# Will this change to a Trainium2 kernel pass its check?

The kernel runs 3 model parts in a row (falcon3, mt5d, qwen306) on the 8 cores of one Trainium2 chip. It is written with Tile and Bass and kept as a source tree under src/, which a build step joins into one file. The check builds it, runs it in the instruction-level simulator with the race detector on, and compares the outputs with a reference. The source before the change passes.

## The change

~~~diff
--- a/src/mt5d/cross.py
+++ b/src/mt5d/cross.py
@@ -74,6 +74,7 @@
     product = lambda i, tiles, n: out.product(k, out.side_by_side(k.bank[BANKS[i]], n, PARTS[i][0][0]), w, mix, tiles, 24 * PARTS[i][1], n, first=False)
     k.P.wait(*p.w_in["wo"], *p.w_in["wcq"])
     full = [k.P.up(product(u, PARTS[u][0], 144)) for u in range(3)]
+    p.mix_arrived = full[0]
     h_in, kept, sq = [], [], []
     for u in range(3):
         h_in.append(stream(k, u, full[u]))
@@ -85,7 +86,7 @@
     product(3, (0, 1, 2), 48)
     k.P.wait(h_in[2])
     q_in = k.P.up(q(k, 0, k.bank[6], (4, 5)))
-    full = k.P.up(product(3, (3, 4, 5), 48))
+    p.wo_free = full = k.P.up(product(3, (3, 4, 5), 48))
     sq.append(squares(k, 2, h_in[2]))
     k.A.wait(q_in)
     q_in = k.A.up(k.act.activation(p.qk[:, 0, 0:128], k.bank[6][:, 0:128], ACT.Copy, scale=SCALE))
--- a/src/qwen306/qkv.py
+++ b/src/qwen306/qkv.py
@@ -5,7 +5,8 @@
 def take_x(k, A):
     p = k.q
     b = k.bank[A]
-    k.V.wait(added(k, b[:, 0:96], lambda s: k.m.next_in[:, s, :]))
+    p.x_arrived = added(k, b[:, 0:96], lambda s: k.m.next_in[:, s, :])
+    k.V.wait(p.x_arrived)
     k.dve.tensor_copy(p.x0[:, 0:6, :], b[:, 0:96].rearrange("p (i n) -> p i n", i=6))
     p.x_in = k.V.up(k.dve.tensor_copy(p.x0[:, 6:8, :], b[:, 0:32].rearrange("p (i n) -> p i n", i=2)))
     p.norm.begin(p.x0[:], "qwen306_g_a", p.x_in, p.h)
--- a/src/schedule.py
+++ b/src/schedule.py
@@ -41,7 +41,7 @@
     for t in range(2):
         with Section(k):
             if t == 0:
-                k.w.hold_sent(p.mix[0])
+                k.w.hold_sent(p.mix[1])
                 load.gate_up(k, 0, "up", 0, 1)
             wo.run(k, t)
         wo.send(k, t)
@@ -52,7 +52,7 @@
     wo.send_squares(k)
     wo.send_residual(k)
     with Section(k):
-        k.w.hold_sent(p.x1g[0])
+        k.w.hold_sent(p.x1g[1])
         k.w.depth = 4
         load.gate_up(k, 0, "up", 1, 2)
         load.gate_up(k, 1)
@@ -65,6 +65,7 @@
         down.first(k)
         down.product(k, (4, 5))
         m_load.self_attention(k, lambda i: load.down(k, 1, 4, ((0,), (1,), (2, 3))[i]))
+        load.down(k, 2, 4)
     down.send(k)
 def mt5d(k):
     p = k.m
@@ -80,20 +81,13 @@
     with Section(k):
         k.w.hold(p.norm.factors(k.bank[5]))
         m_load.cross_attention(k)
+        m_load.head_rows(k, "co")
         down.product(k, (9,))
     qkv.send_factors(k)
     with Section(k):
         down.product(k, (7, 10))
     with Section(k):
         m_attention.run(k)
-        k.w.hold(p.mix_in)
-        m_load.head_rows(k, "co")
-        q_load.keys(k, 0, 4)
-        m_load.paired(k, "gate", "w_gate")
-        m_load.paired(k, "up", "w_up")
-        load.down(k, 2, 4)
-        q_load.keys(k, 4, 8)
-        m_load.plain(k, "down", "w_down")
     m_attention.send(k)
     down.send_rest(k, 0, 160)
     with Section(k):
@@ -107,9 +101,15 @@
         q_qkv.gains(k)
     with Section(k):
         cross.run(k)
-        k.w.hold(*out.parts(k, "wco", (0, 1, 2, 5)))
+        k.w.hold(p.mix_arrived)
+        q_load.keys(k, 0, 4)
+        m_load.paired(k, "gate", "w_gate")
+        m_load.paired(k, "up", "w_up")
+        m_load.plain(k, "down", "w_down")
+        q_load.keys(k, 4, 8)
+        k.w.hold(p.wo_free)
         q_load.front(k, "q")
-        q_load.front(k, "kv")
+        out.parts(k, "wco", (0, 1, 2, 5))
     out.send(k)
     with Section(k):
         k.turner.run(k, 7, (4, 6, 7))
@@ -121,16 +121,14 @@
     qkv.send(k, p.h)
     with Section(k):
         k.w.hold(p.norm.factors(k.bank[6]))
-        q_load.values(k, 0, 2)
+        q_load.front(k, "kv")
         tables(k, GELU)
         down.product(k, (14, 15))
     qkv.send_factors(k)
     with Section(k):
         k.turner.run(k, 6, (4, 5, 7))
     with Section(k):
-        k.w.hold(m_ffn.run(k))
-        q_load.values(k, 2, 8)
-        q_load.rest(k)
+        m_ffn.run(k)
     m_ffn.send_next(k)
     out.send(k)
 def qwen306(k):
@@ -141,6 +139,9 @@
     down.send_rest(k, 160, 368)
     with Section(k):
         q_qkv.take_x(k, 4)
+        k.w.hold(p.x_arrived)
+        q_load.values(k, 0, 8)
+        q_load.rest(k)
         warm(k, 7, 4)
         q_qkv.run(k, 4, 5, 6, 3)
         warm(k, 7, 5)
~~~

## Review

This look opens src/schedule.py to see the order of sections, holds and weight loads around the lines that the change moves.

~~~text
$ cat -n src/schedule.py | sed -n '1,80p'
1	from src.common.consts import Consts
2	from src.common.exchange import Exchange
3	from src.common.kernel import Kernel
4	from src.common.lines import Section
5	from src.common.norms import Columns
6	from src.common.warm import warm
7	from src.falcon3 import attention, down, ffn, front, load, plan, reduce, wo
8	from src.mt5d import attention as m_attention, config as m_config, cross, ffn as m_ffn, load as m_load, memory, out, plan as m_plan, qkv, reduce as m_reduce
9	from src.qwen306 import attention as q_attention, cache, config as q_config, ffn as q_ffn, load as q_load, plan as q_plan, qkv as q_qkv
10	LN_EXP, SILU, GELU = "natural_log_exp_and_others", "silu_and_others", "gelu_apprx_tanh_and_others"
11	def tables(k, name):
12	    k.act.preload_act_table_set(name)
13	def falcon3(k):
14	    p = k.f
15	    with Section(k):
16	        tables(k, LN_EXP)
17	        k.w.depth = 6
18	        load.x(k)
19	        k.c.make(k)
20	        load.gain(k)
21	        load.turn_rows(k)
22	        k.c.load(k)
23	        k.rank = k.pool.partition_id()
24	        load.own_x(k)
25	        k.c.load_core(k)
26	        load.qkv(k)
27	        k.sp_rank = k.sp.partition_id()
28	        k.head = k.sp_rank % m_config.ACTIVE
29	        load.wo(k)
30	        load.gate_up(k, 0, "gate")
31	        k.c.make_rest(k)
32	        front.run(k)
33	    attention.send(k, 0)
34	    with Section(k):
35	        attention.second(k)
36	    attention.send(k, 1)
37	    with Section(k):
38	        k.c.turn_cols(k, k.bank[6])
39	        front.own_x(k)
40	        warm(k, 4, 11)
41	    for t in range(2):
42	        with Section(k):
43	            if t == 0:
44	                k.w.hold_sent(p.mix[0])
45	                load.gate_up(k, 0, "up", 0, 1)
46	            wo.run(k, t)
47	        wo.send(k, t)
48	    with Section(k):
49	        wo.squares(k)
50	        wo.residual(k)
51	        warm(k, 4, 14)
52	    wo.send_squares(k)
53	    wo.send_residual(k)
54	    with Section(k):
55	        k.w.hold_sent(p.x1g[0])
56	        k.w.depth = 4
57	        load.gate_up(k, 0, "up", 1, 2)
58	        load.gate_up(k, 1)
59	        ffn.start(k)
60	        for group in (2, 3):
61	            load.gate_up(k, group)
62	        load.down(k, 0, 4)
63	        k.w.depth = 6
64	        ffn.finish(k, lambda: tables(k, SILU))
65	        down.first(k)
66	        down.product(k, (4, 5))
67	        m_load.self_attention(k, lambda i: load.down(k, 1, 4, ((0,), (1,), (2, 3))[i]))
68	    down.send(k)
69	def mt5d(k):
70	    p = k.m
71	    with Section(k):
72	        qkv.gained(k, ("wq", "wk", "wv"), "mt5d_g_a")
73	        down.others(k, 6)
74	        down.product(k, (6,))
75	    with Section(k):
76	        tables(k, LN_EXP)
77	        p.norm.square(p.y0[:], reduce.add_up(k, 0, 4))
78	        down.product(k, (8,), by_dve=True)
79	    qkv.send(k, p.y0)
80	    with Section(k):
~~~

The first part of src/schedule.py is open. This look takes the lines from 80 on, where cross attention, the feed-forward part and the qwen306 layer are issued. In what order do the holds and loads stand there before the change?

~~~text
$ cat -n src/schedule.py | sed -n '80,159p'
80	    with Section(k):
81	        k.w.hold(p.norm.factors(k.bank[5]))
82	        m_load.cross_attention(k)
83	        down.product(k, (9,))
84	    qkv.send_factors(k)
85	    with Section(k):
86	        down.product(k, (7, 10))
87	    with Section(k):
88	        m_attention.run(k)
89	        k.w.hold(p.mix_in)
90	        m_load.head_rows(k, "co")
91	        q_load.keys(k, 0, 4)
92	        m_load.paired(k, "gate", "w_gate")
93	        m_load.paired(k, "up", "w_up")
94	        load.down(k, 2, 4)
95	        q_load.keys(k, 4, 8)
96	        m_load.plain(k, "down", "w_down")
97	    m_attention.send(k)
98	    down.send_rest(k, 0, 160)
99	    with Section(k):
100	        qkv.gained(k, ("wcq",), "mt5d_g_c")
101	        cross.residual(k)
102	        memory.turn(k, range(5), (3, 4, 5, 6, 3))
103	        memory.keys(k, (4, 5))
104	        memory.take_values(k, 6, 4, 5, memory.values(k, 6, 4, 5), k.V, k.dve.tensor_copy)
105	        reduce.copy(k)
106	        q_attention.zeros(k)
107	        q_qkv.gains(k)
108	    with Section(k):
109	        cross.run(k)
110	        k.w.hold(*out.parts(k, "wco", (0, 1, 2, 5)))
111	        q_load.front(k, "q")
112	        q_load.front(k, "kv")
113	    out.send(k)
114	    with Section(k):
115	        k.turner.run(k, 7, (4, 6, 7))
116	        down.product(k, (11, 12))
117	    with Section(k):
118	        out.take(k, 5, p.x[:])
119	        p.norm.begin(p.x[:], "mt5d_g_m", p.x_in, p.h)
120	        down.product(k, (13,), by_dve=True)
121	    qkv.send(k, p.h)
122	    with Section(k):
123	        k.w.hold(p.norm.factors(k.bank[6]))
124	        q_load.values(k, 0, 2)
125	        tables(k, GELU)
126	        down.product(k, (14, 15))
127	    qkv.send_factors(k)
128	    with Section(k):
129	        k.turner.run(k, 6, (4, 5, 7))
130	    with Section(k):
131	        k.w.hold(m_ffn.run(k))
132	        q_load.values(k, 2, 8)
133	        q_load.rest(k)
134	    m_ffn.send_next(k)
135	    out.send(k)
136	def qwen306(k):
137	    p = k.q
138	    with Section(k):
139	        tables(k, LN_EXP)
140	        k.turner.run(k, 3, (4, 5, 6))
141	    down.send_rest(k, 160, 368)
142	    with Section(k):
143	        q_qkv.take_x(k, 4)
144	        warm(k, 7, 4)
145	        q_qkv.run(k, 4, 5, 6, 3)
146	        warm(k, 7, 5)
147	        q_attention.scores(k, 4, 5, 6)
148	        warm(k, 7, 7)
149	        q_attention.turned(k, 4, 5, 6)
150	        q_attention.mixed(k, 4)
151	        q_ffn.parts(k, p.wo, p.mix, 2, 2, p.part[0], p.mix_in, p.w_in["wo"])
152	    q_ffn.send(k, p.sum1, p.part[0])
153	    with Section(k):
154	        k.w.hold_sent(p.part[0])
155	        q_load.plain(k, "down", "w_down")
156	        m_reduce.run(k, (3, 4))
157	        reduce.rows(k, (5, 6), reduce.add_up(k, 1, 1))
158	    y0_in = reduce.send(k)
159	    y1_in = m_reduce.send(k)
~~~

src/schedule.py puts loads and products in Sections, imported from src/common/lines.py, with the sends outside them. This look opens that file. How do the lines' up and wait count semaphores, and what does a Section do with order?

~~~text
$ cat -n src/common/lines.py | sed -n '1,80p'
1	class Counter:
2	    def __init__(self, k, name):
3	        self.k, self.sem, self.n, self.base, self.clocks = k, k.tc.alloc_semaphore(name), 0, 0, {}
4	        k.counters.append(self)
5	    def up(self, ins, by=1, line=None):
6	        ins.then_inc(self.sem, by)
7	        self.n += by
8	        self.clocks[self.n] = dict(line.seen)
9	        return self, self.n
10	def implies(mark, other):
11	    (who, n), (c, m) = mark, other
12	    return n >= m if who is c else who.clocks[n].get(c, 0) >= m
13	class Line(Counter):
14	    def __init__(self, k, eng, name):
15	        super().__init__(k, name)
16	        self.eng, self.seen, self.name, self.open = eng, {}, name, set()
17	    def up(self, ins):
18	        mark = super().up(ins, 1, self)
19	        for touched in self.open:
20	            self.k.section.touch(mark, *touched)
21	        self.open = set()
22	        return mark
23	    def wait(self, *marks):
24	        for m in marks:
25	            if m is None:
26	                continue
27	            who, n = m
28	            if n > who.base and n > self.seen.get(who, 0):
29	                self.eng.wait_ge(who.sem, n - who.base)
30	                for c, v in (*who.clocks[n].items(), (who, n)):
31	                    self.seen[c] = max(v, self.seen.get(c, 0))
32	class Engine:
33	    def __init__(self, line):
34	        self.line = line
35	    def __getattr__(self, name):
36	        method, line = getattr(self.line.eng, name), self.line
37	        def call(*args, **kw):
38	            named = (("out" if i == 0 else "", a) for i, a in enumerate(args))
39	            for key, a in (*named, *kw.items()):
40	                if hasattr(a, "tensor"):
41	                    line.open.add((a.tensor.name, key in ("out", "accum_out")))
42	            return method(*args, **kw)
43	        return call
44	class Section:
45	    def __init__(self, k):
46	        self.k, self.done, self.last = k, {}, {}
47	    def __enter__(self):
48	        for c in self.k.counters:
49	            c.base = c.n
50	        self.body = self.k.tc.tile_critical(done=self.done)
51	        self.body.__enter__()
52	        self.k.section = self
53	        return self
54	    def touch(self, mark, name, writes):
55	        who, n = mark
56	        self.last.setdefault((name, writes), {})[who] = n
57	    def marks(self, name):
58	        found = dict(self.last.get((name, True), {}))
59	        if not (found and name in self.k.arena.constants):
60	            for who, n in self.last.get((name, False), {}).items():
61	                found[who] = max(n, found.get(who, 0))
62	        found = list(found.items())
63	        return [m for m in found if not any(implies(o, m) for o in found if o is not m)]
64	    def __exit__(self, *exc):
65	        if exc[0] is None:
66	            for c in self.k.counters:
67	                if c.n > c.base:
68	                    self.done[c.sem, c.n - c.base] = []
69	                assert not getattr(c, "open", None), f"{c.name}: no mark behind the uses of {c.open}"
70	            for name in dict.fromkeys(name for name, _ in self.last):
71	                for who, n in self.marks(name):
72	                    self.done.setdefault((who.sem, n - who.base), []).append(self.k.arena.tensors[name][:])
73	        self.k.section = None
74	        return self.body.__exit__(*exc)
~~~

src/schedule.py calls keys, values, front, rest and plain of q_load, which is src/qwen306/load.py by its import line 9. This look opens it. What does each load write?

~~~text
$ cat -n src/qwen306/load.py | sed -n '1,70p'
1	def paired(k, name, source):
2	    dst = getattr(k.q, name)
3	    src = k.ins["qwen306_" + source].rearrange("(c p m) n -> p c (m n)", p=128, m=2)
4	    k.q.w_in[name] = [k.w.load(dst, dst[:].rearrange("p (c m) n -> p c (m n)", m=2), src)]
5	def plain(k, name, source):
6	    dst = getattr(k.q, name)
7	    k.q.w_in[name] = [k.w.load(dst, dst[:], k.ins["qwen306_" + source].rearrange("(k p) n -> p k n", p=128))]
8	def past(k, name, source, lo, hi):
9	    src = k.ins[source].rearrange("b o (p t) d -> p (b o) (t d)", p=128)
10	    for h in range(lo, hi):
11	        dst = getattr(k.q, name)[h]
12	        mark = k.w.load(dst, dst[:].rearrange("p b t d -> p b (t d)"), src[:, 2 * h:2 * h + 2, :])
13	        k.q.w_in.setdefault(name, []).append(mark)
14	def keys(k, lo, hi):
15	    past(k, "k_rows", "qwen306_k_past", lo, hi)
16	def front(k, names):
17	    for n in names:
18	        paired(k, "w" + n, "w_" + n)
19	def values(k, lo, hi):
20	    past(k, "v_past", "qwen306_v_past", lo, hi)
21	def rest(k):
22	    plain(k, "wo", "w_o")
23	    paired(k, "gate", "w_gate")
24	    paired(k, "up", "w_up")
~~~

src/schedule.py imports the plan of mt5d at line 8. This look opens src/mt5d/plan.py. Where does each mt5d tensor lie, and which tensors share bytes?

~~~text
$ cat -n src/mt5d/plan.py | sed -n '1,80p'
1	from src.common.arena import BF16, F32
2	from src.common.stages import F_DOWN, F_DOWN2, F_FFN, F_FFN2, F_FRONT, M_CO, M_CROSS, M_FFN, M_MID, M_OUT, M_QKV, M_SELF, Q_ATT, Q_QKV
3	from src.mt5d.config import KEYS
4	class Plan:
5	    def __init__(self, a):
6	        self.w_in = {}
7	        A = a.region("A", 24, 15)
8	        self.mem = A.take("m_mem", [128, 5, 768], BF16, (F_DOWN, M_CROSS))
9	        self.memT = A.take("m_memT", [128, 6, 640], BF16, (F_DOWN, M_CROSS))
10	        A = a.region("A")
11	        self.wo = A.take("m_wo", [128, 6, 768], BF16, (F_FFN, M_CROSS))
12	        self.xs = A.take("m_xs", [128, 6, 192], F32, (M_MID, M_CROSS))
13	        self.xsq = a.region("A", 45.75).take("m_xsq", [128, 6, 192], BF16, (M_MID, M_CROSS))
14	        self.xh = a.region("E", 8).take("m_xh", [128, 6, 192], BF16, (M_MID, M_CROSS))
15	        D = a.region("D")
16	        for n in ("wck", "wcv", "wq", "wk", "wv", "wcq"):
17	            setattr(self, n, D.take("m_" + n, [128, 6, 128], BF16, (F_FRONT, M_CROSS)))
18	        self.wco = D.take("m_wco", [128, 768], BF16, (F_FRONT, M_CO))
19	        self.ck = D.take("m_ck", [128, 640], BF16, (F_FRONT, M_CROSS))
20	        self.cv = D.take("m_cv", [128, 5, 128], BF16, (F_FRONT, M_CROSS))
21	        B = a.region("B0")
22	        self.gate = B.take("m_gate", [128, 6, 256], BF16, (F_FFN2, M_FFN))
23	        self.up = B.take("m_up", [128, 6, 256], BF16, (F_FFN2, M_FFN))
24	        self.down = B.take("m_down", [128, 2, 768], BF16, (F_FFN2, M_FFN))
25	        self.h_all = B.take("m_h_all", [128, 8, 144], BF16, (M_QKV, M_FFN))
26	        self.r_all = B.take("m_r_all", [128, 8, 24], F32, (M_QKV, M_FFN))
27	        self.mix_all = B.take("m_mix_all", [128, 8, 192], BF16, (M_SELF, M_CROSS))
28	        self.part_in = B.take("m_part_in", [128, 8, 144], BF16, (M_SELF, Q_ATT))
29	        self.next_in = B.take("m_next_in", [128, 8, 96], BF16, (M_FFN, Q_QKV))
30	        self.part = B.take("m_part", [128, 8, 6, 24], BF16, (M_SELF, Q_ATT))
31	        self.next = B.take("m_next", [128, 6, 16], BF16, (M_FFN, Q_ATT))
32	        self.hid = B.take("m_hid", [128, 2, 192], BF16, (M_FFN, M_FFN))
33	        self.l_g, self.l_act = B.take("m_l_g", [128, 64], F32, (M_FFN, M_FFN)), B.take("m_l_act", [128, 32], F32, (M_FFN, M_FFN))
34	        self.l_hid = B.take("m_l_hid", [128, 2, 16], BF16, (M_FFN, M_FFN))
35	        self.g = [B.take(f"m_g{i}", [128, 2, 192], F32, (M_FFN, M_FFN)) for i in range(2)]
36	        self.act = [B.take(f"m_act{i}", [128, 192], F32, (M_FFN, M_FFN)) for i in range(2)]
37	        self.y1T = B.take("m_y1T", [128, 6, 24], BF16, (M_OUT, Q_ATT))
38	        self.y1r = B.take("m_y1r", [24, 768], BF16, (M_OUT, Q_ATT))
39	        S = a.region("S", 4, 4)
40	        live = (F_DOWN2, Q_ATT)
41	        self.y0 = S.take("m_y0", [128, 6, 24], BF16, live)
42	        self.x = S.take("m_x", [128, 6, 24], F32, live)
43	        self.h = S.take("m_h", [128, 6, 24], BF16, live)
44	        self.sq = S.take("m_sq", [128, 6, 24], BF16, live)
45	        self.r = S.take("m_r", [128, 24], F32, live)
46	        self.small = S.take("m_small", [128, 16], F32, live)
47	        self.qk = S.take("m_qk", [128, 2, 192], BF16, live)
48	        self.mix = S.take("m_mix", [128, 192], BF16, live)
49	        self.inv = S.take("m_inv", [128, 192], F32, live)
50	        self.memT_in, self.cv_in = [], []
51	        S = a.region("S", 13, 8)
52	        self.vT = S.take("m_vT", [128, 192], BF16, (M_QKV, M_SELF))
53	        self.v = S.take("m_v", [128, 2, 128], BF16, (M_QKV, M_SELF))
54	        self.p = [S.take(f"m_p{g}", [128, n], BF16, (M_SELF, M_SELF)) for g, n in enumerate(KEYS)]
55	        self.pT = [S.take(f"m_pT{g}", [128, -(-n // 128), 128], BF16, (M_SELF, M_SELF)) for g, n in enumerate(KEYS)]
56	        S = a.region("S", 13, 8)
57	        self.cp = [S.take(f"m_cp{g}", [128, 640], BF16, (M_CROSS, M_CROSS)) for g in range(3)]
58	        self.cpT = [S.take(f"m_cpT{g}", [128, 5, 128], BF16, (M_CROSS, M_CROSS)) for g in range(3)]
~~~

src/schedule.py imports the plan of qwen306 at line 9. This look opens src/qwen306/plan.py. Where are the front weights placed, and over which earlier tensors?

~~~text
$ cat -n src/qwen306/plan.py | sed -n '1,80p'
1	from src.common.arena import BF16, F32
2	from src.common.stages import F_FFN2, M_CO, M_FFN, Q_ATT, Q_FFN, Q_OUT, Q_QKV
3	class Plan:
4	    def __init__(self, a):
5	        self.w_in = {}
6	        B = a.region("B1")
7	        self.v_past, self.k_rows = ([B.take(f"q_{n}{h}", [128, 2, 4, 128], BF16, (F_FFN2 + 1, last)) for h in range(8)]
8	                                    for n, last in (("v_past", Q_ATT), ("k_rows", Q_QKV)))
9	        self.kT = a.region("A", 24).take("q_kT", [128, 16, 512], BF16, (M_CO, Q_ATT))
10	        C = a.region("C")
11	        self.gate, self.up = (C.take("q_" + n, [128, 8, 384], BF16, (M_FFN, Q_FFN)) for n in ("gate", "up"))
12	        self.sum1 = a.region("X").take("q_sum1", [128, 8, 128], BF16, (M_CO, Q_OUT))
13	        self.sum2 = a.region("B0", 29.5).take("q_sum2", [128, 8, 128], BF16, (M_CO, Q_OUT))
14	        A = a.region("A")
15	        late = (M_CO, Q_OUT)
16	        self.wq = A.take("q_wq", [128, 8, 256], BF16, late)
17	        self.wk = A.take("q_wk", [128, 8, 128], BF16, late)
18	        self.wv = A.take("q_wv", [128, 8, 128], BF16, late)
19	        self.wo = A.take("q_wo", [128, 2, 1024], BF16, late)
20	        self.down = A.take("q_down", [128, 3, 1024], BF16, late)
21	        E = a.region("E", 0, 8)
22	        live = (M_CO, Q_OUT)
23	        self.qpad = E.take("q_qpad", [128, 16, 32], BF16, live)
24	        self.qrow = E.take("q_qrow", [128, 4, 32], BF16, live)
25	        self.x = E.take("q_x", [128, 8, 16], F32, live)
26	        self.x0 = E.take("q_x0", [128, 8, 16], BF16, live)
27	        self.h = E.take("q_h", [128, 8, 16], BF16, live)
28	        self.sq = E.take("q_sq", [128, 8, 16], BF16, live)
29	        self.r = E.take("q_r", [128, 16], F32, live)
30	        self.col = E.take("q_col", [16, 1], F32, live)
31	        self.u, self.usq, self.ur, self.t, self.gain, self.gain_cos = (
32	            E.take("q_" + n, [128, 48], F32, live) for n in ("u", "usq", "ur", "t", "gain", "gain_cos"))
33	        self.inv = E.take("q_inv", [128, 32], F32, live)
34	        self.k = E.take("q_k", [128, 16], BF16, live)
35	        self.v = E.take("q_v", [16, 128], BF16, live)
36	        self.s2 = E.take("q_s2", [128, 16], F32, live)
37	        self.small = E.take("q_small", [128, 8], F32, live)
38	        self.p = E.take("q_p", [128, 528], BF16, live)
39	        self.pT = E.take("q_pT", [128, 5, 32], BF16, live)
40	        self.mix = E.take("q_mix", [128, 2, 16], BF16, live)
41	        self.part = [E.take(f"q_part{i}", [128, 128], BF16, live) for i in range(2)]
42	        self.g = E.take("q_g", [128, 2, 48], F32, live)
43	        self.act = E.take("q_act", [128, 48], F32, live)
44	        self.hid = E.take("q_hid", [128, 3, 16], BF16, live)
45	        S = a.region("S", 13, 5)
46	        self.y2T = S.take("q_y2T", [128, 8, 16], BF16, (Q_FFN, Q_OUT))
47	        self.y2r = S.take("q_y2r", [16, 1024], BF16, (Q_FFN, Q_OUT))
~~~

The plans show q_wq, q_wk and q_wv in region A over m_wo. This look opens src/mt5d/cross.py, which the change edits. Which products up to line 80 read m_wo?

~~~text
$ cat -n src/mt5d/cross.py | sed -n '1,80p'
1	from src.common import norms, softmax
2	from src.common.kernel import ACT, ALU, X, ds
3	from src.mt5d import attention, memory, out
4	from src.mt5d.config import DIM, GROUPS, HALVES, OWN, SCALE
5	PARTS = (((0, 1), 0, 6), ((2, 3), 0, 6), ((4, 5), 0, 6), (tuple(range(6)), 6, 2))
6	BANKS = (0, 1, 2, 7)
7	R, MINUS = 12, 14
8	def part(i):
9	    tiles, core, n = PARTS[i]
10	    return slice(tiles[0], tiles[-1] + 1), slice(24 * core, 24 * core + 24 * n)
11	def residual(k):
12	    for (tiles, core, n), bank in zip(PARTS, BANKS):
13	        for i in tiles:
14	            at = 24 * n * (i - tiles[0])
15	            mm = k.pe.matmul(k.bank[bank][:, at:at + 24 * n].rearrange("p (r n) -> p r n", r=n), k.c.ident[:],
16	                             k.m.h_all[:, core:core + n, 24 * i:24 * i + 24], start=i == tiles[0], stop=False, skip_group_check=True)
17	    k.P.up(mm)
18	def product_of(k, i):
19	    tiles, _, n = PARTS[i]
20	    return k.bank[BANKS[i]][:, 0:24 * n * len(tiles)].rearrange("p (i n) -> p i n", n=24 * n)
21	def stream(k, i, full):
22	    k.A.wait(full)
23	    return k.A.up(k.act.copy(k.m.xh[(slice(None), *part(i))], product_of(k, i)))
24	def keep(k, i, after):
25	    k.V.wait(after)
26	    return k.V.up(k.dve.tensor_copy(k.m.xs[(slice(None), *part(i))], product_of(k, i)))
27	def squares(k, i, h_in):
28	    at = (slice(None), *part(i))
29	    k.A.wait(h_in)
30	    return k.A.up(k.act.activation(k.m.xsq[at], k.m.xh[at], ACT.Square))
31	def own(k, after):
32	    k.G.wait(*after)
33	    k.m.x_in = k.G.up(k.pool.tensor_copy(k.m.x[:], k.m.xs[:, :, ds(k.rank * OWN, OWN)]))
34	def q(k, t, bank, tiles):
35	    p = k.m
36	    lo, n = HALVES[t]
37	    for j in tiles:
38	        mm = k.pe.matmul(bank[:, 0:n], p.wcq[:, j, :], p.xh[:, j, lo:lo + n], start=j == 0, stop=j == 5)
39	    return mm
40	def sums(k, t, bank, after):
41	    p = k.m
42	    lo, n = HALVES[t]
43	    k.P.wait(*after)
44	    for row in range(0, 128, n):
45	        for j in range(6):
46	            mm = k.pe.matmul(bank[row:row + n, 0:1], p.xsq[:, j, lo:lo + n], k.c.ones[:, 0:1], start=j == 0, stop=j == 5)
47	    return k.P.up(mm)
48	def scores(k, g):
49	    p = k.m
50	    for head, token, n, row in GROUPS[g]:
51	        half = slice(64 * head, 64 * head + 64)
52	        for bank, lo, hi in ((g, 0, 512), (3 + g, 512, 640)):
53	            mm = k.pe.matmul(k.bank[bank][row:row + n, 0:hi - lo], p.qk[half, 0, token:token + n], p.ck[half, lo:hi], start=True, stop=True)
54	    return k.P.up(mm)
55	def maxima(k, g, full, factor):
56	    p = k.m
57	    m, m2, r, minus = (p.small[:, i:i + 1] for i in (g, 3 + g, R + g // 2, MINUS + g // 2))
58	    k.V.wait(full)
59	    k.dve.reduce_max(m, k.bank[g][:], X)
60	    last = k.V.up(k.dve.reduce_max(m2, k.bank[3 + g][:, 0:128], X))
61	    if g != 1:
62	        k.V.wait(factor)
63	        last = k.V.up(k.dve.tensor_scalar(minus, r, -1.0, None, ALU.mult))
64	    k.V.wait(last)
65	    return k.V.up(k.dve.scalar_tensor_tensor(m, m, m2, minus, ALU.max, ALU.mult))
66	def exps(k, g, ready):
67	    p = k.m
68	    m, scale = (p.small[:, i:i + 1] for i in (g, R + g // 2))
69	    softmax.exps(k, p.cp[g][:, 0:512], k.bank[g][:], m, scale, ready)
70	    return softmax.exps(k, p.cp[g][:, 512:640], k.bank[3 + g][:, 0:128], m, scale, ready)
71	def run(k):
72	    p = k.m
73	    mix, w = p.mix_all, p.wo
74	    product = lambda i, tiles, n: out.product(k, out.side_by_side(k.bank[BANKS[i]], n, PARTS[i][0][0]), w, mix, tiles, 24 * PARTS[i][1], n, first=False)
75	    k.P.wait(*p.w_in["wo"], *p.w_in["wcq"])
76	    full = [k.P.up(product(u, PARTS[u][0], 144)) for u in range(3)]
77	    h_in, kept, sq = [], [], []
78	    for u in range(3):
79	        h_in.append(stream(k, u, full[u]))
80	        kept.append(keep(k, u, h_in[u]))
~~~

Lines 73 to 76 of src/mt5d/cross.py give three products of m_wo with m_mix_all; the last product and wo_free lie beyond line 80, which that look did not show. This look takes the rest. Does anything read m_wo, or write or read m_xs, after wo_free?

~~~text
$ cat -n src/mt5d/cross.py | sed -n '80,120p'
80	        kept.append(keep(k, u, h_in[u]))
81	        if u < 2:
82	            sq.append(squares(k, u, h_in[u]))
83	    k.P.wait(h_in[1])
84	    q(k, 0, k.bank[6], range(4))
85	    product(3, (0, 1, 2), 48)
86	    k.P.wait(h_in[2])
87	    q_in = k.P.up(q(k, 0, k.bank[6], (4, 5)))
88	    full = k.P.up(product(3, (3, 4, 5), 48))
89	    sq.append(squares(k, 2, h_in[2]))
90	    k.A.wait(q_in)
91	    q_in = k.A.up(k.act.activation(p.qk[:, 0, 0:128], k.bank[6][:, 0:128], ACT.Copy, scale=SCALE))
92	    factor = norms.rsqrt(k, p.small[:, R:R + 1], k.bank[5][:, 0:1], DIM, sums(k, 0, k.bank[5], sq))
93	    h_in.append(stream(k, 3, full))
94	    late = squares(k, 3, h_in[3])
95	    k.P.wait(q_in, *kept[:2])
96	    ready = [maxima(k, 0, scores(k, 0), factor)]
97	    kept.append(keep(k, 3, h_in[3]))
98	    second = scores(k, 1)
99	    memory.values(k, 6, 0, 2)
100	    k.P.wait(kept[3])
101	    q_in = k.P.up(q(k, 1, k.bank[7], range(6)))
102	    ready.append(maxima(k, 1, second, factor))
103	    k.V.wait(q_in)
104	    q_in = k.V.up(k.dve.tensor_scalar(p.qk[:, 0, 128:192], k.bank[7][:, 0:64], SCALE, None, ALU.mult))
105	    read, factor = norms.power(k, p.small[:, R + 1:R + 2], k.bank[5][:, 0:1], DIM, sums(k, 1, k.bank[5], [late, factor]))
106	    values = memory.values(k, 6, 2, 4, 256)
107	    k.P.wait(q_in, read, kept[2])
108	    ready.append(maxima(k, 2, scores(k, 2), factor))
109	    memory.take_values(k, 6, 0, 4, values, k.V, k.dve.tensor_copy)
110	    own(k, kept)
111	    done = [exps(k, g, ready[g]) for g in range(3)]
112	    turn = lambda g: attention.turned(k, p.cp[g], p.cpT[g], [(g, 0, k.V, k.dve.tensor_copy)] + [(3 + g, 2, k.A, k.act.copy)] * (g == 2), done[g])
113	    weigh = lambda g: attention.weighed(k, g, p.cv, p.cpT[g], 640, turns[g])
114	    turns = [turn(0), turn(1)]
115	    k.P.wait(*p.cv_in)
116	    weighs = [weigh(0)]
117	    turns.append(turn(2))
118	    weighs += [weigh(1), weigh(2)]
119	    for t in range(2):
120	        attention.divided(k, t, *weighs[t + 1])
~~~

Lines 89 to 120 of src/mt5d/cross.py hold no further product of m_wo; wo_free is the P mark behind line 88, and own reads m_xs after every kept mark. What do the docs say of tile_critical's entry and done map?

~~~text
$ grep -rnE 'tile_critical|clobber_nop' docs
(library or docs, not printed)
~~~

The grep in docs pointed to docs/trainium-docs/programming-models/02-tile.md lines 118 to 180. This look opens them. What must hold for done entries and for reads of a tensor under a done mark?

~~~text
$ cat -n docs/trainium-docs/programming-models/02-tile.md | sed -n '116,184p'
(library or docs, not printed)
~~~

02-tile.md showed that with done entries Tile orders a body against earlier work on its tensors and their aliases, while order within the body is the kernel's. The values and wo now load inside the section that reads them. This look opens src/qwen306/attention.py. Is every read of v_past behind a wait for its own load?

~~~text
$ cat -n src/qwen306/attention.py | sed -n '1,54p'
1	from src.common import softmax
2	from src.common.arena import BF16
3	from src.common.kernel import ALU, X
4	from src.qwen306.config import SCALE
5	def zeros(k):
6	    p = k.q
7	    k.pool.memset(p.qrow[:], 0.0)
8	    k.pool.memset(p.sum2[:], 0.0)
9	    p.zeroed = k.G.up(k.pool.memset(p.qpad[:], 0.0))
10	def scores(k, A, B, C):
11	    p, c = k.q, k.c
12	    b, n = k.bank[C], k.bank[A]
13	    k.P.wait(p.k_in, p.pad_in, p.v_in)
14	    new = k.P.up(k.pe.matmul(n[:, 0:16], p.qrow[:].rearrange("p j n -> p (j n)"), p.k[:], start=True, stop=True))
15	    for i in range(4):
16	        for j in range(4):
17	            mm = k.pe.matmul(b[32 * j:32 * j + 32, :], p.qpad[:, 4 * j + i, :], p.kT[:, 4 * j + i, :], start=i == 0, stop=i == 3)
18	    full = k.P.up(mm)
19	    k.V.wait(new)
20	    m, m2, r, r2 = (p.small[:, i:i + 1] for i in range(4))
21	    k.V.wait(k.V.up(k.dve.tensor_tensor(p.s2[:], n[:, 0:16], c.pair[:], ALU.add)))
22	    k.dve.reduce_max(m2, p.s2[:], X)
23	    k.V.wait(full)
24	    ready = softmax.shift(k, m, SCALE, k.V.up(k.dve.reduce_max(m, b[:], X)), m2)
25	    softmax.exps(k, p.p[:, 0:512], b[:], m, SCALE, ready, r)
26	    done = softmax.exps(k, p.p[:, 512:528], p.s2[:], m, SCALE, ready, r2)
27	    p.p_in, p.inverse = done, softmax.inverse(k, r, done, r2)
28	def turned(k, A, B, C):
29	    p, c, r = k.q, k.c, k.q.small[:, 2:3]
30	    t = k.bank[B].bitcast(BF16)
31	    k.P.wait(p.p_in)
32	    k.pe.transpose(t[0:16, 512:640], p.p[:, 512:528], c.ident[:])
33	    for i in range(4):
34	        mm = k.pe.transpose(t[:, 128 * i:128 * i + 128], p.p[:, 128 * i:128 * i + 128], c.ident[:])
35	    k.V.wait(k.P.up(mm))
36	    k.dve.tensor_copy(p.pT[0:16, 4, :].rearrange("p (j n) -> p j n", j=4), t[0:16, 512:640].rearrange("p (j n) -> p j n", j=4)[:, :, 0:8])
37	    p.pT_in = k.V.up(k.dve.tensor_copy(p.pT[:, 0:4, :].rearrange("p t (j n) -> p t j n", j=4),
38	                                      t[:, 0:512].rearrange("p (t j n) -> p t j n", t=4, j=4)[:, :, :, 0:8]))
39	    k.P.wait(p.inverse)
40	    s = k.bank[C]
41	    k.A.wait(k.P.up(k.pe.matmul(s[:, 0:32], r.to_broadcast([128, 128]), c.ident_f[:].rearrange("p (j n) -> p j n", j=4)[:, :, 0:8], start=True, stop=True)))
42	    p.inv_in = k.A.up(k.act.copy(p.inv[:], s[:, 0:32]))
43	def mixed(k, A):
44	    p = k.q
45	    k.P.wait(p.pT_in)
46	    o = k.bank[A]
47	    k.pe.matmul(o[:, 0:32], p.v[:], p.pT[0:16, 4, :], start=True, stop=False, skip_group_check=True)
48	    for i in range(16):
49	        k.P.wait(p.w_in["v_past"][i // 2])
50	        for t in range(4):
51	            mm = k.pe.matmul(o[:, 2 * i:2 * i + 2], p.v_past[i // 2][:, i % 2, t, :], p.pT[:, t, 2 * i:2 * i + 2], start=False, stop=t == 3, skip_group_check=True)
52	    k.V.wait(k.P.up(mm), p.inv_in)
53	    order = "p (b g) -> p g b"
54	    p.mix_in = k.V.up(k.dve.tensor_tensor(p.mix[:], o[:, 0:32].rearrange(order, g=2), p.inv[:].rearrange(order, g=2), ALU.mult))
~~~

src/qwen306/attention.py line 49 waits for each tensor of v_past before line 51 reads it. This look opens src/qwen306/ffn.py, where parts takes the mark list of wo as its last argument. Does parts wait for that list before its first matmul on q_wo?

~~~text
$ cat -n src/qwen306/ffn.py | sed -n '1,40p'
1	from src.common.arena import BF16
2	from src.common.kernel import ACT, ALU
3	from src.common.products import added, columns, plain
4	def parts(k, w, src, depth, bank, out, after, loaded):
5	    b = k.bank[bank]
6	    k.P.wait(after, *loaded)
7	    k.A.wait(columns(k, b, w, src, 8, depth, 16))
8	    k.A.up(k.act.copy(out[:], b[:, 0:128]))
9	def send(k, dst, src):
10	    k.x.gather(dst[:], src[:], "R p f -> S p R f")
11	def total(k, parts_in, bank, out, x):
12	    p = k.q
13	    b = k.bank[bank]
14	    k.V.wait(added(k, b[:, 0:128], lambda s: parts_in[:, s, :]), p.x_in)
15	    return k.V.up(k.dve.tensor_tensor(out[:], b[:, 0:128].rearrange("p (i n) -> p i n", i=8), x[:], ALU.add))
16	def hidden(k, factor, bank):
17	    p = k.q
18	    b = k.bank[bank]
19	    k.P.wait(p.norm.ready, *p.w_in["gate"], *p.w_in["up"])
20	    columns(k, b, p.gate, p.h, 3, 8, 16, plain)
21	    k.V.wait(columns(k, b, p.up, p.h, 3, 8, 16, plain, at=48), factor)
22	    wide = p.r[:].unsqueeze(1).to_broadcast([128, 6, 16])
23	    scaled = k.V.up(k.dve.tensor_tensor(p.g[:].rearrange("p i (m n) -> p (i m) n", n=16), b[:, 0:96].rearrange("p (m n) -> p m n", n=16), wide, ALU.mult))
24	    k.A.wait(scaled)
25	    act = k.A.up(k.act.activation(p.act[:], p.g[:, 0, :], ACT.Silu))
26	    k.V.wait(act)
27	    return k.V.up(k.dve.tensor_tensor(p.hid[:].rearrange("p m n -> p (m n)"), p.act[:], p.g[:, 1, :], ALU.mult))
28	def rows(k, total_in, banks):
29	    p, c = k.q, k.c
30	    k.P.wait(total_in)
31	    for h in range(2):
32	        b = k.bank[banks[h]].bitcast(BF16)
33	        for i in range(4):
34	            full = k.pe.transpose(b[0:16, 128 * i:128 * i + 128], p.y2T[:, 4 * h + i, :], c.ident[:])
35	        line, copy = (k.A, k.act.copy) if h else (k.V, k.dve.tensor_copy)
36	        line.wait(k.P.up(full))
37	        dst = p.y2r[:, 512 * h:512 * h + 512].rearrange("p (c n m) -> p c m n", c=2, m=2)
38	        line.up(copy(dst, b[0:16, 0:512].rearrange("p (c m n) -> p c m n", c=2, m=2)))
39	def store(k):
40	    k.nc.scalar.dma_start(out=k.outs[2][:, :], in_=k.q.y2r[:])
~~~

src/qwen306/ffn.py line 6 waits for the wo list before line 7, as src/qwen306/attention.py line 49 does for each tensor of v_past. Both reads now share a section with their loads.

## Verdict

1. The change moves weight loads between sections, replaces their holds and holds the other sent tensor.
2. q_wq (A 0 to 4 KiB) overwrites m_wo (A 0 to 9). Before, the marks of out.parts guarded it. Now wo_free, the P mark behind cross.py line 88, does; lines 89 to 120 read m_wo no more.
3. q_wk and q_wv (A 4 to 8) load three sections later, q_wo (A 8 to 12, over m_wo and m_xs) in the qwen306 section. Tile orders aliases across section edges (02-tile.md line 154).
4. Values and wo now load in the section that reads them, where Tile adds no wait between load and read. This risk weighs most. attention.py line 49 waits per tensor of v_past and qwen306/ffn.py line 6 waits for wo.
5. The hold on wo_free waits for a P mark which needs no load issued behind it. That part stays likely.

Forecast: passes.

## The check

~~~text
tile_stack_falcon3_mt5d_qwen306.py: 41 modules, 1867 lines
Relative error of output 0 in the simulator: 4.505e-03
Relative error of output 1 in the simulator: 7.315e-03
Relative error of output 2 in the simulator: 7.254e-03
1 passed
~~~

## What the pass rests on

The check passed, so no moved load lost its order. The load of q_wq is the one that shares bytes with a tensor read in the same section, where Tile adds no wait. What does the check report once the hold on wo_free is gone and the hold on mix_arrived stays?

The hold on p.wo_free in src/schedule.py makes the SP queue wait for the P mark behind src/mt5d/cross.py line 89 before q_wq is loaded over bytes of m_wo. Inside a section Tile adds no wait between the two aliases. Without the hold SP knows the mark of the first product, mix_arrived, while later products still read m_wo through the fifth. The write of q_wq is then unordered with those reads, so the race detector should report a data race.

~~~diff
--- a/src/schedule.py
+++ b/src/schedule.py
@@ -107,7 +107,6 @@
         m_load.paired(k, "up", "w_up")
         m_load.plain(k, "down", "w_down")
         q_load.keys(k, 4, 8)
-        k.w.hold(p.wo_free)
         q_load.front(k, "q")
         out.parts(k, "wco", (0, 1, 2, 5))
     out.send(k)
~~~

The build should succeed and the run should end with a RaceCondition between the SP-queue DMA that writes q_wq and a PE matmul that reads m_wo in the cross-attention section, likely on line 7 of src/mt5d/out.py.

~~~text
tile_stack_falcon3_mt5d_qwen306.py: 41 modules, 1866 lines
E   concourse.bass_interp.WorkerRaceCondition: Worker process crashed during simulation: 1 (exit code 1), 2 (exit code 1), 3 (exit code 1), 4 (exit code 1), 5 (exit code 1), 6 (exit code 1), 7 (exit code 1), 8 (exit code 1)
E   Worker 1 raised bass_rust.RaceCondition: Single-core race (core 0)
E   WRITE(timed_kernel/q_wq_254) without proper synchronization with prior op READ(timed_kernel/m_wo_177) which is PE instruction #1067, but this WRITE is only synchronized with PE instructions through #1038. The current op is SDMA packets on HWDGE queue of SP (qSPDynamicHW) engines 0,1,2,3,4,5,6,7,8,9,10,11,12,13,14,15 (#55 on engine 0).
E   Prior Instruction I-2090 :  PE Matmult out=[dt.float32@bank7_set:[[512, 128], [1, 48]]] in=[dt.bfloat16@timed_kernel/m_mix_all_195_set+144:[[1536, 128], [1, 48]], dt.bfloat16@timed_kernel/m_wo_177_set:[[4608, 128], [2, 128]]] start_tensor_calc=False stop_tensor_calc=False tile_size=(128, 128) tile_position=(0, 0)  layer=timed_kernel
E   Current Instruction I-2345 :  SP DMACopy wait:S[w1]>=144 out=[dt.bfloat16@timed_kernel/q_wq_254_set:[[2048, 128], [512, 4], [1, 512]]] in=[dt.bfloat16@qwen306_w_q_set:[[512, 128], [65536, 4], [1, 512]]] queue=qSPDynamicHW mode=Copy oob_is_err=True cce_op=AluOpType.bypass single_packet=False ant_dge_precooked=True  update:S[w1]+=16 layer=timed_kernel
E   Prior READ AP: PhysicalAccessPattern(ap=[[4608, 128], [2, 128]], offset=0, dtype=dt.bfloat16, dynamic_ap_info=None, memref='timed_kernel/m_wo_177', memsetref='timed_kernel/m_wo_177_set', shape_register=None, bass_ap=None)
E   Current WRITE AP: PhysicalAccessPattern(ap=[[2048, 128], [512, 4], [1, 512]], offset=0, dtype=dt.bfloat16, dynamic_ap_info=None, memref='timed_kernel/q_wq_254', memsetref='timed_kernel/q_wq_254_set', shape_register=None, bass_ap=None)
E   Shadow view of prior READ:1315
E   Shadow view of current WRITE:1495
E   Prior Instruction Traceback:
E     File "test_sim_stack_falcon3_mt5d_qwen306.py", line 1161, in test_tile_stack_falcon3_mt5d_qwen306
E       _rtest()
E     File "test_sim_stack_falcon3_mt5d_qwen306.py", line 867, in test_tile_stack_falcon3_mt5d_qwen306
E       _ret = tile_stack_falcon3_mt5d_qwen306_kernel(tc, ins, outs)
E     File "src/main.py:6, in tile_stack_falcon3_mt5d_qwen306_kernel
E       schedule__run(tc, ins, outs)
E     File "src/schedule.py:192, in schedule__run
E       schedule__mt5d(k)
E     File "src/schedule.py:103, in schedule__mt5d
E       mt5d_cross__run(k)
E     File "src/mt5d/cross.py:86, in mt5d_cross__run
E       product(3, (0, 1, 2), 48)
E     File "src/mt5d/cross.py:74, in <lambda>
E       product = lambda i, tiles, n: mt5d_out__product(k, mt5d_out__side_by_side(k.bank[mt5d_cross__BANKS[i]], n, mt5d_cross__PARTS[i][0][0]), w, mix, tiles, 24 * mt5d_cross__PARTS[i][1], n, first=False)
E     File "src/mt5d/out.py:7, in mt5d_out__product
E       mm = k.pe.matmul(out(i), w[:, c, common_tokens__pairs(i)], mix[:, c, lo:lo + n], start=first and i == tiles[0] and c == 0, stop=c == 5,
E     File "src/common/lines.py:42, in call
E       return method(*args, **kw)
E   Current Instruction Traceback:
E     File "test_sim_stack_falcon3_mt5d_qwen306.py", line 1161, in test_tile_stack_falcon3_mt5d_qwen306
E       _rtest()
E     File "test_sim_stack_falcon3_mt5d_qwen306.py", line 867, in test_tile_stack_falcon3_mt5d_qwen306
E       _ret = tile_stack_falcon3_mt5d_qwen306_kernel(tc, ins, outs)
E     File "src/main.py:6, in tile_stack_falcon3_mt5d_qwen306_kernel
E       schedule__run(tc, ins, outs)
E     File "src/schedule.py:192, in schedule__run
E       schedule__mt5d(k)
E     File "src/schedule.py:110, in schedule__mt5d
E       qwen306_load__front(k, "q")
E     File "src/qwen306/load.py:18, in qwen306_load__front
...
E     File "src/common/stream.py:13, in load
E       mark = slot.up(self.line.eng.dma_start(out=dst, in_=src), 16, self.line)
E   caused by RuntimeError: in instruction I-2345: OpDebugInfo(OpDebugInfoData { op_name: None, tensorizer_id: None, filename: Some("tile_stack_falcon3_mt5d_qwen306.py"), lineno: Some(134), bass_funcname: Some("common_stream__Stream.load"), kernel_name: Some("test_tile_stack_falcon3_mt5d_qwen306:timed_kernel"), 
E   (The other workers' errors are in this exception's `raised`, and on stderr.)
1 failed
~~~

## Why

src/qwen306/plan.py places q_wq over bytes of m_wo from src/mt5d/plan.py, and the section of src/schedule.py that calls cross.run uses both. The changed kernel passes with SP holding for wo_free, the P mark behind the fifth product, before it loads q_wq. With that hold removed and the one on mix_arrived kept, the check raised RaceCondition: the q_wq write was synchronized with PE instructions through #1038, while #1067, from product(3, (0, 1, 2), 48), read m_wo. The runs do not isolate the other moved loads or the changed hold_sent calls. In these versions the q_wq load held where SP waited for wo_free or for the marks of out.parts, and raced where its last hold was on the first product's mark.

Read before the verdict: src/schedule.py:1-80, src/schedule.py:80-159, src/common/lines.py:1-80, src/qwen306/load.py:1-70, src/mt5d/plan.py:1-80, src/qwen306/plan.py:1-80, src/mt5d/cross.py:1-80, src/mt5d/cross.py:80-120, docs/trainium-docs/programming-models/02-tile.md:116-184, src/qwen306/attention.py:1-54, src/qwen306/ffn.py:1-40.
